# Will this change to a Trainium2 kernel pass its check?

The kernel runs 3 model parts in a row (wavlm, owsm, tinymoe) on the 8 cores of one Trainium2 chip. It is written with Tile and Bass and kept as a source tree under src/, which a build step joins into one file. The check builds it, runs it in the instruction-level simulator with the race detector on, and compares the outputs with a reference. The source before the change passes.

## The change

~~~diff
--- a/src/common/conv.py
+++ b/src/common/conv.py
@@ -1,10 +1,12 @@
-from src.common.hw import ALU
+from src.common.hw import ACT, ALU
 from src.common.mm import mm
 def diagonals(cx, out, columns):
     for j, col in enumerate(columns):
-        cx.nc.vector.tensor_scalar(out[:, j, :], cx.consts.ident[:], col, None, ALU.mult)
         if j % 3 == 2:
+            cx.nc.scalar.activation(out[:, j, :], cx.consts.ident[:], ACT.Copy, scale=col)
             yield
+        else:
+            cx.nc.vector.tensor_scalar(out[:, j, :], cx.consts.ident[:], col, None, ALU.mult)
 def convolve(cx, ps, diag, shifted, start=True):
     taps = diag.shape[1]
     for j in range(taps):
--- a/src/common/norm.py
+++ b/src/common/norm.py
@@ -15,7 +15,7 @@
         self.plan, self.name = plan, name
     def get(self, part):
         return self.plan.fresh(self.name + part)
-def layer_norm(cx, tiles, z, order, count, out, bank, gain=None, bias=None):
+def layer_norm(cx, tiles, z, order, count, out, bank, gain=None, bias=None, parts=None):
     nc = cx.nc
     m, n = z.shape[1], z.shape[2]
     c, sq, r = tiles.get("_c"), tiles.get("_sq"), tiles.get("_r")
@@ -28,7 +28,10 @@
     column_sums(cx, ps[:, 0:n], [sq[:, t, :] for t in order])
     yield
     inverse_root(cx, r[:], ps[:, 0:n], count, cx.consts.eps[:, 0:1])
-    nc.vector.tensor_tensor(out if gain is None else c[:], c[:], over(r[:], m), ALU.mult)
+    dst = out if gain is None else c[:]
+    for first, end, done in parts or [(0, m, lambda: None)]:
+        nc.vector.tensor_tensor(dst[:, first:end, :], c[:, first:end, :], over(r[:], end - first), ALU.mult)
+        done()
     if gain is not None:
         for t in range(m):
             g, b = gain[:, t : t + 1], bias[:, t : t + 1]
--- a/src/owsm/cgmlp.py
+++ b/src/owsm/cgmlp.py
@@ -3,15 +3,19 @@
 from src.common.mm import mm, over
 from src.common.norm import centre, column_sums, inverse_root
 from src.owsm.config import MLP, PAD, SEEN, TOK
-from src.owsm.handover import seen
+from src.owsm.handover import PART, seen
 MINE = MLP // CORES
 def inputs(cx, t, banks):
-    for n, i in enumerate((2, 3, 0, 1)):
-        ps = cx.arena.bank(banks[n % len(banks)], "o_in")[:, 0:TOK]
-        for k in range(SEEN):
-            mm(cx, ps, t.win[:, k, i * P : (i + 1) * P], seen(t, k), start=k == 0, stop=k == SEEN - 1)
+    order = (2, 3, 0, 1)
+    ps = {i: cx.arena.bank(bank, "o_in")[:, 0:TOK] for i, bank in zip(order, banks)}
+    for half in range(2):
+        for i in order:
+            for k in range(PART * half, PART * (half + 1)):
+                mm(cx, ps[i], t.win[:, k, i * P : (i + 1) * P], seen(t, k), start=k == 0, stop=k == SEEN - 1)
+        yield
+    for i in order:
         out = t.val[:, i % 2, :] if i > 1 else t.gate[:, i, 1 : TOK + 1]
-        cx.nc.scalar.activation(out, ps, ACT.Gelu_apprx_tanh, bias=t.bias[:, i : i + 1], scale=1.0)
+        cx.nc.scalar.activation(out, ps[i], ACT.Gelu_apprx_tanh, bias=t.bias[:, i : i + 1], scale=1.0)
 def local_stats(cx, t, bank):
     nc = cx.nc
     sums = cx.arena.bank(bank, "o_vsum")[:, 0:TOK]
--- a/src/owsm/handover.py
+++ b/src/owsm/handover.py
@@ -1,5 +1,6 @@
 from src.common.norm import layer_norm
 from src.owsm.config import D, REPEAT, SEEN
+PART = SEEN // 2
 class Narrow:
     def __init__(self, tiles):
         self.tiles = tiles
@@ -7,9 +8,12 @@
         tile = self.tiles.get(part)
         return tile if part == "_r" else tile[:, 0:SEEN, :]
 def take_over(cx, t, y0T, bank):
-    yield from layer_norm(cx, Narrow(t.norm_x), y0T, REPEAT, D, t.xmine[:], bank)
-    out = t.xh[:].rearrange("p r f n -> p r (f n)")
-    cx.exchange.gather("o_x", out, t.xmine[:].rearrange("p f n -> p (f n)"), "R p f -> S p R f")
+    def send(half):
+        at = slice(PART * half, PART * (half + 1))
+        out = t.xh[:, :, at, :].rearrange("p r f n -> p r (f n)")
+        cx.exchange.gather(f"o_x{half}", out, t.xmine[:, at, :].rearrange("p f n -> p (f n)"), "R p f -> S p R f")
+    parts = [(PART * h, PART * (h + 1), lambda h=h: send(h)) for h in range(2)]
+    yield from layer_norm(cx, Narrow(t.norm_x), y0T, REPEAT, D, t.xmine[:], bank, parts=parts)
 def seen(t, k):
     return t.xh[:, :, k, :]
 
--- a/src/owsm/merge.py
+++ b/src/owsm/merge.py
@@ -13,8 +13,10 @@
 def attention_branch(cx, t, bank):
     return branch(cx, t, bank, t.bo_rows, tiles_of(t, WO, KT // 2), [t.mixes[:, r] for r in range(KT)], 0)
 def gated_branch(cx, t, bank):
-    inputs = [t.gateds[:, r, f] for r in range(KT) for f in range(2)]
-    return branch(cx, t, bank, t.bout_rows, tiles_of(t, WOUT, KT // 2), inputs, HALF)
+    order = [(r, f) for f in range(2) for r in range(KT)]
+    weights = tiles_of(t, WOUT, KT // 2)
+    inputs = [t.gateds[:, r, f] for r, f in order]
+    return branch(cx, t, bank, t.bout_rows, [weights[2 * r + f] for r, f in order], inputs, HALF)
 def smooth(cx, t, branch_no, bank):
     first = branch_no * HALF
     ps = cx.arena.bank(bank, "o_smooth")[:, 0 : HALF * 2 * OWN].rearrange("p (m u n) -> p m u n", m=HALF, u=2)
--- a/src/owsm/mlp.py
+++ b/src/owsm/mlp.py
@@ -34,5 +34,6 @@
 def store(cx, t):
     rows = cx.outs[1][:, :]
     cx.nc.sync.dma_start(out=rows[0:OWN], in_=t.y1[:])
-    cx.nc.sync.dma_start(out=rows[OWN:].rearrange("(c n) d -> c n d", n=OWN), in_=t.y1_all, cond=cx.pid < 1)
+    out = rows[OWN:].rearrange("(c n) d -> n c d", n=OWN)
+    cx.nc.sync.dma_start(out=out, in_=t.y1_all.rearrange("c n d -> n c d"), cond=cx.pid < 1)
 
--- a/src/owsm/windows.py
+++ b/src/owsm/windows.py
@@ -13,10 +13,9 @@
     fill((v, v, v), t.sendm[:], t.parts[:, 0, :])
     out, src = (x[:].rearrange("p r u n -> p r (u n)") for x in (t.mixes, t.sendm))
     cx.exchange.scatter("o_mix", out, src, "R p S f -> S p R f")
-def send_gated(cx, t):
+def send_gated(cx, t, f):
     v, a = cx.nc.vector.tensor_copy, cx.nc.scalar.copy
-    for f in range(2):
-        fill((v, v, v) if f else (a, v, v), t.sendg[:, :, f], t.parts[:, 1 + f, :])
-    out, src = (x[:].rearrange("p r f u n -> p r (f u n)") for x in (t.gateds, t.sendg))
-    cx.exchange.scatter("o_gated", out, src, "R p S f -> S p R f")
+    fill((a, v, v), t.sendg[:, :, f], t.parts[:, 1 + f, :])
+    out, src = (x[:, :, f].rearrange("p r u n -> p r (u n)") for x in (t.gateds, t.sendg))
+    cx.exchange.scatter(f"o_gated{f}", out, src, "R p S f -> S p R f")
 
--- a/src/schedule.py
+++ b/src/schedule.py
@@ -33,7 +33,7 @@
 from src.wavlm.plan import make_plan as w_plan
 ORDERED = {getattr(mybir.EngineType, e) for e in ("PE", "Activation", "DVE", "SP")}
 TRANSFERS = ["w_mix", "w_ffn1_x", "w_ffn1_y", "w_ffn0_x", "w_ffn0_y", "w_y1", "w_y0"]
-TRANSFERS += ["o_x", "o_stats", "o_mix", "o_gated", "o_merge", "o_ffn_x", "o_ffn_y", "o_y1", "t_x", "t_parts"]
+TRANSFERS += ["o_x0", "o_x1", "o_stats", "o_mix", "o_gated0", "o_gated1", "o_merge", "o_ffn_x", "o_ffn_y", "o_y1", "t_x", "t_parts"]
 def run(tc, ins, outs):
     with tc.manual_schedule(engines=ORDERED):
         cx = Ctx(tc, ins, outs)
@@ -70,8 +70,10 @@
     w.pack.turn(7)
     w_qkv.two_heads(cx, w)
     w_qkv.third_head(cx, w)
+    attention = w_attend.attend(cx, w)
+    step(attention)
     w_qkv.values(cx, w)
-    finish(w_attend.attend(cx, w))
+    finish(attention)
     w_attend.send_mix(cx, w)
     w_load.turn_own(cx, w)
     warm(cx, 7, 14)
@@ -87,6 +89,7 @@
     f1 = w_ffn.make_ffn(cx, w, 1, ((0, 5), (6, 7)), (4, 3))
     f1.give_tokens()
     finish(f1.ups(0), zero)
+    prepared = o_prep.prepare(cx, o, 3)
     use(cx, "gelu")
     f1.activate(0)
     f0 = w_ffn.make_ffn(cx, w, 0, ((1, 2), (6, 7)), (2, 3))
@@ -96,7 +99,7 @@
     step(ups)
     cx.stream.after(cx.last_mm)
     o_load.load_qkv(cx, o)
-    finish(ups)
+    finish(ups, prepared)
     f1.activate(1)
     use(cx, "exp")
     finish(f1.downs(1))
@@ -108,7 +111,6 @@
     cx.stream.after(cx.last_mm)
     o_load.load_branches(cx, o)
     t_load.load_past(cx, t, "keys")
-    finish(o_prep.prepare(cx, o, 5))
     weave(last, ups)
     weave(o_hand.take_over(cx, o, w.y0T[:, :, W_OWN + PART :], 0), ups)
     finish(ups)
@@ -124,36 +126,39 @@
     finish(f0.downs(0))
     f0.park(w.parked)
     finish(o_prep.fold_qkv(cx, o, 5))
-    o_cgmlp.inputs(cx, o, (6, 7))
+    finish(o_cgmlp.inputs(cx, o, (6, 7, 0, 1)))
     cx.stream.after(cx.last_mm)
     o_load.load_merge(cx, o)
     o_load.load_ffn(cx, o)
     use(cx, "exp")
-    o_attend.queries_keys(cx, o, (0, 1))
-    weave(o_cgmlp.local_stats(cx, o, 4), o_attend.values(cx, o, (3, 5)))
+    o_attend.queries_keys(cx, o, (2, 3))
+    weave(o_cgmlp.local_stats(cx, o, 4), o_attend.values(cx, o, (5, 6)))
     attention, norm = o_attend.attend(cx, o, 5), o_cgmlp.norm_values(cx, o, (6, 7))
     finish(attention)
     o_win.send_mix(cx, o)
     finish(norm)
-    finish(o_cgmlp.gate(cx, o, (6, 7)))
-    o_win.send_gated(cx, o)
-    keys = t_load.turn_keys(cx, t, (0, 1))
+    cx.stream.after(cx.last_mm)
+    t_load.load_past(cx, t, "vals")
+    gate = o_cgmlp.gate(cx, o, (6, 7))
+    for f in range(2):
+        step(gate)
+        o_win.send_gated(cx, o, f)
+    finish(o_merge.attention_branch(cx, o, 0))
+    o_merge.smooth(cx, o, 0, 1)
+    keys = t_load.turn_keys(cx, t, (4, 5))
     last = w_ffn.last_norm(cx, w, 0, f0, 3)
     weave(last, keys)
-    finish(w_finish.turn_back(cx, w, 1, 4), w_finish.turn_back(cx, w, 0, 5))
-    finish(keys)
-    finish(o_merge.attention_branch(cx, o, 0))
-    o_merge.smooth(cx, o, 0, 1)
     gated = o_merge.gated_branch(cx, o, 2)
     step(gated)
     cx.stream.after(cx.last_mm)
-    t_load.load_past(cx, t, "vals")
     t_load.load_weights(cx, t)
     t_load.load_out(cx, t)
     finish(gated)
     o_merge.smooth(cx, o, 1, 3)
     ready = t_load.prepare(cx, t, (0, 1))
-    weave(o_merge.merge(cx, o, own, (4, 5)), ready)
+    merge = o_merge.merge(cx, o, own, (4, 5))
+    step(merge)
+    finish(w_finish.turn_back(cx, w, 1, 6), w_finish.turn_back(cx, w, 0, 7), keys, merge)
     weave(o_mlp.norm(cx, o, 4), ready)
     use(cx, "silu")
     f = o_mlp.make_ffn(cx, o, ((2,), (3,)), (6, 7))
@@ -182,5 +187,5 @@
     t_finish.project_out(cx, t)
     warm(cx, 7, 12)
     o_mlp.store(cx, o)
-    t_finish.add_up(cx, t, o.y1[0:SEQ, :])
+    t_finish.add_up(cx, t, o.y1T[:, :, 0:SEQ])
 
--- a/src/tinymoe/finish.py
+++ b/src/tinymoe/finish.py
@@ -1,20 +1,28 @@
-from src.common.hw import ALU, P
-from src.common.mm import mm
-from src.tinymoe.config import D, SEQ
+from src.common.hw import BF, CORES, P
+from src.common.mm import add_tiles, mm, transpose_tiles
+from src.tinymoe.config import KT, SEEN, SEQ
 def project_out(cx, t):
-    for n in range(3):
-        at = slice(512 * n, 512 * (n + 1))
-        ps = cx.arena.bank(n, "t_out")[0:SEQ, :]
-        mm(cx, ps, t.mixT2[:], t.wo2[:, at], start=True)
-        mm(cx, ps, t.mixT1[:], t.wo1[:, at], stop=True)
-        (cx.nc.vector.tensor_copy if n % 2 else cx.nc.scalar.copy)(t.parts[0:SEQ, at], ps)
+    ps = cx.arena.bank(0, "t_out")[:, 0 : KT * SEQ].rearrange("p (m n) -> p m n", m=KT)
+    for m in range(KT):
+        at = slice(P * m, P * (m + 1))
+        mm(cx, ps[:, m], t.wo2[:, at], t.mixT2[:], start=m == 0)
+        mm(cx, ps[:, m], t.wo1[:, at], t.mixT1[:], stop=True)
+    cx.nc.vector.tensor_copy(t.parts[:, 0], ps)
     whole = t.parts[:]
-    cx.exchange.to_root("t_parts", whole, lambda r: whole[SEQ * r : SEQ * (r + 1), :], t.parts[0:SEQ, :])
+    cx.exchange.to_root("t_parts", whole, lambda r: whole[:, r], t.parts[:, 0])
 def add_up(cx, t, x):
-    for n in range(3):
-        at = slice(512 * n, 512 * (n + 1))
-        ps = cx.arena.bank(3 + n, "t_sum")[0:SEQ, :]
-        mm(cx, ps, t.sel[:], t.parts[:, at], start=True, stop=True)
-        cx.nc.vector.tensor_tensor(t.y2[:, at], ps, x[:, 512 * (n % 2) : 512 * (n % 2) + 512], ALU.add)
-        cx.nc.sync.dma_start(out=cx.outs[2][:, at], in_=t.y2[:, at])
+    nc = cx.nc
+    ps = cx.arena.bank(1, "t_sum")[:, 0 : KT * SEQ].rearrange("p (m n) -> p m n", m=KT)
+    for r in range(CORES):
+        mm(cx, ps, cx.consts.ident[:], t.parts[:, r], start=r == 0)
+    add_tiles(cx, ps[:, 0:SEEN], x)
+    add_tiles(cx, ps[:, SEEN:KT], x[:, 0 : KT - SEEN], stop=True)
+    nc.vector.tensor_copy(t.y2T[:], ps)
+    halves = KT // 2
+    for h in range(2):
+        rows = cx.arena.bank(2 + h, "t_y2_ps", BF)
+        transpose_tiles(cx, [rows[0:SEQ, i * P : (i + 1) * P] for i in range(halves)], [t.y2T[:, h * halves + i] for i in range(halves)])
+        at = slice(h * halves * P, (h + 1) * halves * P)
+        (nc.vector.tensor_copy if h else nc.scalar.copy)(t.y2[:, at], rows[0:SEQ, 0 : halves * P])
+        nc.sync.dma_start(out=cx.outs[2][:, at], in_=t.y2[:, at])
 
--- a/src/tinymoe/load.py
+++ b/src/tinymoe/load.py
@@ -33,7 +33,6 @@
     ident = cx.consts.ident[0:ROWS, 0:ROWS].rearrange("p (b g) -> p b g", g=GROUP)
     with nc.allow_low_precision("sums of zeros and a one"):
         nc.vector.tensor_reduce(t.mine[:, 0:SEQ], ident, AX.X, ALU.add)
-        nc.vector.tensor_reduce(t.sel[:], cx.consts.ident[:].rearrange("p (r b) -> p b r", b=SEQ), AX.X, ALU.add)
     nc.gpsimd.memset(t.qz[:], 0.0)
     yield
     gains = t.vec.all("g_a")
--- a/src/tinymoe/plan.py
+++ b/src/tinymoe/plan.py
@@ -15,7 +15,6 @@
         wo2=([P, D], BF),
         wo1=([HD, D], BF),
         qz=([P, PAIRS, ROWS], BF),
-        sel=([P, SEQ], BF),
         h=([P, SEEN, SEQ], BF),
         sq=([P, SEEN, SEQ], BF),
         r=([P, SEQ], F32),
@@ -31,9 +30,9 @@
         mixT1=([HD, SEQ], BF),
         mx=([ROWS, 2], F32),
     )
-    t.put(Book("own"), y2=([SEQ, D], BF))
+    t.put(Book("own"), y2=([SEQ, D], BF), y2T=([P, KT, SEQ], BF))
     book = Book("swap", swap_start)
-    t.put(book, hall=([P, CORES, SEEN, SEQ], BF), parts=([P, D], BF))
+    t.put(book, hall=([P, CORES, SEEN, SEQ], BF), parts=([P, CORES, KT, SEQ], BF))
     book = cx.const_book
     t.put(book, cos=([SEQ, 4, HALF], F32), sin=([SEQ, 4, HALF], F32), turn=([SEQ, 2, HALF], BF), mine=([ROWS, P], BF))
     t.__dict__["vec"] = Pack(cx, book, "tvec", 12)
--- a/src/wavlm/finish.py
+++ b/src/wavlm/finish.py
@@ -16,6 +16,7 @@
     q.dma_start(out=head[0:PART], in_=t.y0[0:PART, b, :])
     q.dma_start(out=tail[0:TAIL], in_=t.y0[PART:OWN, b, :])
     root = cx.pid < 1
-    q.dma_start(out=head[PART:].rearrange("(c n) d -> c n d", n=PART), in_=t.y0_all[b][:, 0:PART, :], cond=root)
-    q.dma_start(out=tail[TAIL:].rearrange("(c n) d -> c n d", n=TAIL), in_=t.y0_all[b][:, PART:OWN, :], cond=root)
+    for out, n, at in ((head[PART:], PART, slice(0, PART)), (tail[TAIL:], TAIL, slice(PART, OWN))):
+        src = t.y0_all[b][:, at, :].rearrange("c n d -> n c d")
+        q.dma_start(out=out.rearrange("(c n) d -> n c d", n=n), in_=src, cond=root)
 
--- a/src/wavlm/qkv.py
+++ b/src/wavlm/qkv.py
@@ -14,6 +14,8 @@
     return ps
 def two_heads(cx, t):
     pack = t.pack
+    for s, w in enumerate((t.wq, t.wk)):
+        cx.nc.vector.tensor_copy(t.wqk2[:, :, 64 * s : 64 * s + 64], w[:, :, P:W])
     ps = contract(cx, t, 4, "w_q01", t.wq)
     put_queries(cx, t.q0[0:64], ps[0:64], pack.col("b_q")[0:64])
     put_queries(cx, t.q1[64:128], ps[64:128], pack.col("b_q")[64:128])
@@ -21,14 +23,12 @@
     cx.nc.scalar.activation(t.k01[:], ps[:], ACT.Identity, bias=pack.col("b_k"), scale=1.0)
 def third_head(cx, t):
     pack = t.pack
-    for s, w in enumerate((t.wq, t.wk)):
-        cx.nc.vector.tensor_copy(t.wqk2[:, :, 64 * s : 64 * s + 64], w[:, :, P:W])
     ps = contract(cx, t, 6, "w_qk2", t.wqk2)
     put_queries(cx, t.q2[0:64], ps[0:64], pack.col("b_q", 1)[0:64])
     cx.nc.scalar.activation(t.k2[0:64], ps[64:128, :], ACT.Identity, bias=pack.col("b_k", 1)[0:64], scale=1.0)
 def values(cx, t):
     for i in range(QT):
-        ps = cx.arena.bank(7, "w_v")
+        ps = cx.arena.bank(6 + i % 2, "w_v")
         for k in range(KT):
             mm(cx, ps[:, 0:W], t.xT[:, k, i * P : (i + 1) * P], t.wv[:, k, :], start=k == 0)
         mm(cx, ps[:, 0:W], cx.consts.ones[:], t.bv[:], stop=True)
~~~

## Review

The diff moves bank numbers, generators and exchange names in src/schedule.py, so the order of the whole kernel decides most hazards: banks 6 and 7 in values, banks 0, 1, 6 and 7 in inputs, turn_back, add_up. The question is in which order the unchanged source issues these steps from run() down, and which banks are given to the neighbours.

~~~text
$ cat -n src/schedule.py | sed -n '34,113p'
34	ORDERED = {getattr(mybir.EngineType, e) for e in ("PE", "Activation", "DVE", "SP")}
35	TRANSFERS = ["w_mix", "w_ffn1_x", "w_ffn1_y", "w_ffn0_x", "w_ffn0_y", "w_y1", "w_y0"]
36	TRANSFERS += ["o_x", "o_stats", "o_mix", "o_gated", "o_merge", "o_ffn_x", "o_ffn_y", "o_y1", "t_x", "t_parts"]
37	def run(tc, ins, outs):
38	    with tc.manual_schedule(engines=ORDERED):
39	        cx = Ctx(tc, ins, outs)
40	        w = w_plan(cx)
41	        o = o_plan(cx, w.swap_end, w.after_out, w.after_y0)
42	        t = t_plan(cx, o.swap_end)
43	        open_exchange(cx, w, o, t)
44	        f0 = wavlm(cx, w, o, t)
45	        ready = owsm(cx, w, o, t, f0)
46	        tinymoe(cx, w, o, t, ready)
47	    cx.close()
48	def open_exchange(cx, w, o, t):
49	    dram = cx.nc.dram_tensor
50	    y0 = [dram(f"y0_block{b}", [CORES - 1, W_OWN, W_D], BF) for b in range(2)]
51	    w.__dict__["y0_all"] = [y[:, :, :] for y in y0]
52	    o.__dict__["y1_all"] = dram("y1_rows", [CORES - 1, O_OWN, O_D], BF)[:, :, :]
53	    cx.nc.gpsimd.memset(t.parts[:], 0.0)
54	    tiles = [w.got, w.peer0, w.peer1, w.back0, w.back1, o.xh, o.stats, o.mixes, o.gateds, o.back, o.hpeer, o.fback, t.hall, t.parts]
55	    cx.exchange = Exchange(cx, [x[:] for x in tiles] + w.y0_all + [o.y1_all], TRANSFERS)
56	def wavlm(cx, w, o, t):
57	    warm(cx, 7, 10)
58	    w_load.load_inputs(cx, w)
59	    w_load.clear(cx, w)
60	    w_load.load_vectors(cx, w)
61	    w_load.load_bias(cx, w)
62	    use(cx, "exp")
63	    w_load.load_own(cx, w)
64	    w_load.load_weights(cx, w)
65	    w_load.load_rows(cx, w)
66	    o_load.load_vectors(cx, o)
67	    t_load.load_vectors(cx, t)
68	    o_prep.clear(cx, o)
69	    w_load.turn_tokens(cx, w)
70	    w.pack.turn(7)
71	    w_qkv.two_heads(cx, w)
72	    w_qkv.third_head(cx, w)
73	    w_qkv.values(cx, w)
74	    finish(w_attend.attend(cx, w))
75	    w_attend.send_mix(cx, w)
76	    w_load.turn_own(cx, w)
77	    warm(cx, 7, 14)
78	    cx.stream.after(w_attend.take_mix(cx, w))
79	    o_load.load_first(cx, o)
80	    o_load.load_bias(cx, o)
81	    one, zero = w_out.out_proj(cx, w, 1, 3, 4), w_out.out_proj(cx, w, 0, 1, 2)
82	    step(one, 3)
83	    step(zero)
84	    step(one)
85	    step(zero)
86	    finish(one)
87	    f1 = w_ffn.make_ffn(cx, w, 1, ((0, 5), (6, 7)), (4, 3))
88	    f1.give_tokens()
89	    finish(f1.ups(0), zero)
90	    use(cx, "gelu")
91	    f1.activate(0)
92	    f0 = w_ffn.make_ffn(cx, w, 0, ((1, 2), (6, 7)), (2, 3))
93	    f0.give_tokens()
94	    ups = f1.ups(1)
95	    finish(f0.ups(0))
96	    step(ups)
97	    cx.stream.after(cx.last_mm)
98	    o_load.load_qkv(cx, o)
99	    finish(ups)
100	    f1.activate(1)
101	    use(cx, "exp")
102	    finish(f1.downs(1))
103	    f1.give_sums()
104	    finish(f1.downs(0))
105	    ups = f0.ups(1)
106	    last = w_ffn.last_norm(cx, w, 1, f1, 0)
107	    step(last)
108	    cx.stream.after(cx.last_mm)
109	    o_load.load_branches(cx, o)
110	    t_load.load_past(cx, t, "keys")
111	    finish(o_prep.prepare(cx, o, 5))
112	    weave(last, ups)
113	    weave(o_hand.take_over(cx, o, w.y0T[:, :, W_OWN + PART :], 0), ups)
~~~

Lines 37 to 113 gave the order of run() and wavlm(): values stands before attend at 73 and 74, prepare with bank 5 at 111. They end before the owsm hunk and tinymoe(). Open hazards so far: bank 6 and 7 reuse in values, an early prepare at bank 3, and t.parts memset at 53. The question is what stands around inputs, send_gated, turn_back and add_up in the remaining lines.

~~~text
$ cat -n src/schedule.py | sed -n '113,190p'
113	    weave(o_hand.take_over(cx, o, w.y0T[:, :, W_OWN + PART :], 0), ups)
114	    finish(ups)
115	    return f0
116	def owsm(cx, w, o, t, f0):
117	    own = w.y0T[:, :, W_OWN + PART :]
118	    use(cx, "gelu")
119	    f0.activate(0)
120	    f0.activate(1)
121	    finish(o_prep.fold_inputs(cx, o, 4))
122	    finish(f0.downs(1))
123	    f0.give_sums()
124	    finish(f0.downs(0))
125	    f0.park(w.parked)
126	    finish(o_prep.fold_qkv(cx, o, 5))
127	    o_cgmlp.inputs(cx, o, (6, 7))
128	    cx.stream.after(cx.last_mm)
129	    o_load.load_merge(cx, o)
130	    o_load.load_ffn(cx, o)
131	    use(cx, "exp")
132	    o_attend.queries_keys(cx, o, (0, 1))
133	    weave(o_cgmlp.local_stats(cx, o, 4), o_attend.values(cx, o, (3, 5)))
134	    attention, norm = o_attend.attend(cx, o, 5), o_cgmlp.norm_values(cx, o, (6, 7))
135	    finish(attention)
136	    o_win.send_mix(cx, o)
137	    finish(norm)
138	    finish(o_cgmlp.gate(cx, o, (6, 7)))
139	    o_win.send_gated(cx, o)
140	    keys = t_load.turn_keys(cx, t, (0, 1))
141	    last = w_ffn.last_norm(cx, w, 0, f0, 3)
142	    weave(last, keys)
143	    finish(w_finish.turn_back(cx, w, 1, 4), w_finish.turn_back(cx, w, 0, 5))
144	    finish(keys)
145	    finish(o_merge.attention_branch(cx, o, 0))
146	    o_merge.smooth(cx, o, 0, 1)
147	    gated = o_merge.gated_branch(cx, o, 2)
148	    step(gated)
149	    cx.stream.after(cx.last_mm)
150	    t_load.load_past(cx, t, "vals")
151	    t_load.load_weights(cx, t)
152	    t_load.load_out(cx, t)
153	    finish(gated)
154	    o_merge.smooth(cx, o, 1, 3)
155	    ready = t_load.prepare(cx, t, (0, 1))
156	    weave(o_merge.merge(cx, o, own, (4, 5)), ready)
157	    weave(o_mlp.norm(cx, o, 4), ready)
158	    use(cx, "silu")
159	    f = o_mlp.make_ffn(cx, o, ((2,), (3,)), (6, 7))
160	    f.give_tokens()
161	    finish(f.ups(0))
162	    f.activate(0)
163	    step(ready, 3)
164	    finish(f.ups(1))
165	    f.activate(1)
166	    finish(f.downs(1))
167	    f.give_sums()
168	    use(cx, "exp")
169	    finish(f.downs(0))
170	    step(ready, 3)
171	    cx.nc.scalar.copy(o.y1T[:], f.finish())
172	    w_finish.store(cx, w, 1)
173	    w_finish.store(cx, w, 0)
174	    return ready
175	def tinymoe(cx, w, o, t, ready):
176	    t_qkv.norm_input(cx, t, o.y1T[:, :, 0:SEQ])
177	    o_mlp.turn_back(cx, o, 6)
178	    finish(ready)
179	    warm(cx, 7, 12)
180	    t_qkv.project_new(cx, t)
181	    t_attend.attend(cx, t)
182	    t_finish.project_out(cx, t)
183	    warm(cx, 7, 12)
184	    o_mlp.store(cx, o)
185	    t_finish.add_up(cx, t, o.y1[0:SEQ, :])
~~~

Lines 116 to 185 show load_past vals at 150, after the first step of gated_branch; the change puts it before gate, and o.y1T is written at 171 before add_up reads it. Open hazards: the memory under the vals load, keys tiles interleaved with merge. The diff touches src/tinymoe/load.py, so the question is what load_past and turn_keys write.

~~~text
$ cat -n src/tinymoe/load.py | sed -n '1,80p'
1	from src.common.hw import ALU, AX, BF, P
2	from src.common.mm import transpose_tiles
3	from src.tinymoe.config import GROUP, HALF, HD, KT, PAIRS, PAST, QW, ROWS, SCALE, SEEN, SEQ, ST
4	def load_vectors(cx, t):
5	    t.vec.add("g_a", cx.ins["tinymoe_g_a"][:])
6	    loads = list(t.vec.loads)
7	    for i, key in enumerate(("cos", "sin")):
8	        loads.append((t.turn[:, i, :], cx.ins["tinymoe_" + key][:, :].to_broadcast([SEQ, HALF])))
9	    cx.stream.load([t.vec.tiles.rows[:], t.turn[:]], loads)
10	def load_past(cx, t, name):
11	    past = cx.ins[f"tinymoe_{name[0]}_past"][:, :, :, :].rearrange("b o (p s) e -> p (b o) (s e)", p=P)
12	    tile = getattr(t, name)
13	    flat = tile[:].rearrange("p b s e -> p b (s e)")
14	    cx.stream.load([tile[:]], [(flat[:, b : b + 4, :], past[:, b : b + 4, :]) for b in range(0, SEQ, 4)])
15	def load_weights(cx, t):
16	    pairs, at = [], 0
17	    for key, n in (("q", QW), ("k", HD), ("v", HD)):
18	        w = cx.ins["tinymoe_w_" + key][:, :].rearrange("(k p) n -> p k n", p=P)
19	        pairs += [(t.w[:, k : k + 6, at : at + n], w[:, k : k + 6, :]) for k in (0, 6)]
20	        at += n
21	    cx.stream.load([t.w[:]], pairs)
22	def load_out(cx, t):
23	    wo = cx.ins["tinymoe_w_o"]
24	    cx.stream.load([t.wo2[:], t.wo1[:]], [(t.wo2[:], wo[0:P, :]), (t.wo1[:], wo[P:QW, :])])
25	def prepare(cx, t, banks):
26	    nc = cx.nc
27	    t.vec.turn(banks[0])
28	    for i, tile in enumerate((t.cos, t.sin)):
29	        for j in range(4):
30	            nc.vector.tensor_scalar(tile[:, j, :], t.turn[:, i, :], SCALE if j < GROUP else 1.0, None, ALU.mult)
31	    yield
32	    nc.gpsimd.memset(t.mine[:], 0.0)
33	    ident = cx.consts.ident[0:ROWS, 0:ROWS].rearrange("p (b g) -> p b g", g=GROUP)
34	    with nc.allow_low_precision("sums of zeros and a one"):
35	        nc.vector.tensor_reduce(t.mine[:, 0:SEQ], ident, AX.X, ALU.add)
36	        nc.vector.tensor_reduce(t.sel[:], cx.consts.ident[:].rearrange("p (r b) -> p b r", b=SEQ), AX.X, ALU.add)
37	    nc.gpsimd.memset(t.qz[:], 0.0)
38	    yield
39	    gains = t.vec.all("g_a")
40	    for k in range(KT):
41	        nc.vector.tensor_scalar(t.w[:, k, :], t.w[:, k, :], gains[:, k : k + 1], None, ALU.mult)
42	        if k % 4 == 3:
43	            yield
44	    nc.vector.tensor_tensor(t.w[:, 0:4, :], t.w[:, 0:4, :], t.w[:, SEEN:KT, :], ALU.add)
45	    yield
46	def turn_keys(cx, t, banks):
47	    for p in range(PAIRS):
48	        ps = cx.arena.bank(banks[p % 2], "t_keysT_ps", BF)
49	        for half in range(2):
50	            out = ps[64 * half : 64 * half + 64]
51	            transpose_tiles(cx, [out[:, s * P : (s + 1) * P] for s in range(ST)], [t.keys[:, 2 * p + half, s, :] for s in range(ST)])
52	        (cx.nc.vector.tensor_copy if p % 2 else cx.nc.scalar.copy)(t.keysT[:, p, 0:PAST], ps[:, 0:PAST])
53	        yield
~~~

Lines 10 to 14 load vals through cx.stream; lines 46 to 53 show turn_keys taking banks[p % 2] in each of its PAIRS rounds and yielding after each. The diff gives keys banks (4, 5) and finishes it together with a merge that was stepped once with (4, 5) too. The question is whether merge in src/owsm/merge.py holds its banks over a yield and uses them afterwards.

~~~text
$ cat -n src/owsm/merge.py | sed -n '1,60p'
1	from src.common.conv import convolve
2	from src.common.hw import P
3	from src.common.mm import add_tiles, bias_rows, mm, project, run
4	from src.owsm.config import HALF, KT, OWN, WIDE
5	from src.owsm.plan import MERGE, WO, WOUT
6	def tiles_of(t, names, per):
7	    return [getattr(t, n)[:, k, :] for n in names for k in range(per)]
8	def branch(cx, t, bank, rows, weights, inputs, first):
9	    ps = cx.arena.bank(bank, "o_branch")[:, 0 : HALF * 2 * WIDE].rearrange("p (m u n) -> p m u n", m=HALF, u=2)
10	    mm(cx, ps, rows[:], t.edge[:], start=True)
11	    yield from project(cx, ps, weights, inputs, HALF, each=16)
12	    cx.nc.scalar.copy(t.pair[:, first : first + HALF], ps)
13	def attention_branch(cx, t, bank):
14	    return branch(cx, t, bank, t.bo_rows, tiles_of(t, WO, KT // 2), [t.mixes[:, r] for r in range(KT)], 0)
15	def gated_branch(cx, t, bank):
16	    inputs = [t.gateds[:, r, f] for r in range(KT) for f in range(2)]
17	    return branch(cx, t, bank, t.bout_rows, tiles_of(t, WOUT, KT // 2), inputs, HALF)
18	def smooth(cx, t, branch_no, bank):
19	    first = branch_no * HALF
20	    ps = cx.arena.bank(bank, "o_smooth")[:, 0 : HALF * 2 * OWN].rearrange("p (m u n) -> p m u n", m=HALF, u=2)
21	    for i in range(HALF):
22	        convolve(cx, ps[:, i], t.mdiag[:, first + i], lambda j: t.pair[:, first + i, :, j : j + OWN], start=i == 0)
23	    cx.nc.vector.tensor_copy(t.m[:, first : first + HALF], ps)
24	def merge(cx, t, xown, banks):
25	    weights = tiles_of(t, MERGE, HALF)
26	    ps = cx.arena.bank(banks[0], "o_merge")[:, 0 : KT * OWN].rearrange("p (m n) -> p m n", m=KT)
27	    run(project(cx, ps, weights, [t.m[:, k, 1, :] for k in range(KT)], KT, first=True))
28	    cx.nc.vector.tensor_copy(t.part[:], ps)
29	    cx.exchange.swap("o_merge", t.back[:], t.part[:])
30	    ps = cx.arena.bank(banks[1], "o_merge")[:, 0 : KT * OWN].rearrange("p (m n) -> p m n", m=KT)
31	    bias_rows(cx, ps, t.mb_rows, 0, KT, OWN)
32	    add_tiles(cx, ps[:, 0:6, :], xown)
33	    add_tiles(cx, ps[:, 6:8, :], xown[:, 0:2, :])
34	    run(project(cx, ps, weights, [t.m[:, k, 0, :] for k in range(KT)], KT, last=False))
35	    yield
36	    add_tiles(cx, ps, t.back[:], stop=True)
37	    cx.nc.scalar.copy(t.x2[:], ps)
~~~

Lines 30 to 37 show that merge keeps banks[1], bank 5 under name ps, open over the yield at 35 and adds into it at 36. With keys on (4, 5) a key round may take bank 5 in between. The diff calls cx.arena.bank in many places, so the question is whether arena.bank in src/common/arena.py makes a second taker wait for a release, or reuses the memory.

~~~text
$ cat -n src/common/arena.py | sed -n '1,80p'
1	from contextlib import ExitStack
2	from dataclasses import dataclass
3	from concourse import bass
4	from src.common.hw import BANK, F32, P, size_of
5	KB = 1024
6	SIZES = {
7	    "const": 9.5,
8	    "swap": 24.25,
9	    "attn": 54,
10	    "ffn": 37,
11	    "work": 22,
12	    "mid": 46,
13	    "own": 15.25,
14	}
15	REGIONS, _at = {}, 0
16	for _name, _kb in SIZES.items():
17	    REGIONS[_name] = (int(_at * KB), int(_kb * KB))
18	    _at += _kb
19	class Book:
20	    def __init__(self, region, start=0):
21	        self.base, self.size = REGIONS[region]
22	        self.at, self.region = start, region
23	    def take(self, shape, dtype):
24	        n = size_of(dtype)
25	        for d in shape[1:]:
26	            n *= d
27	        n = -(-n // 32) * 32
28	        here = self.at
29	        self.at += n
30	        assert self.at <= self.size, f"region {self.region}: {self.at} of {self.size} bytes"
31	        return self.base + here
32	@dataclass
33	class Slot:
34	    offset: int
35	    shape: tuple
36	    dtype: object
37	class Arena:
38	    def __init__(self, tc):
39	        self.tc, self.stack = tc, ExitStack()
40	        self.sbuf = self.stack.enter_context(tc.tile_pool(name="arena", bufs=1))
41	        self.psum = self.stack.enter_context(tc.tile_pool(name="banks", bufs=1, space=bass.MemoryType.PSUM))
42	    def tile(self, slot, name):
43	        return self.sbuf.tile(list(slot.shape), slot.dtype, name=name, offset=slot.offset)
44	    def bank(self, i, name, dtype=F32, banks=1):
45	        cols = banks * BANK // size_of(dtype)
46	        return self.psum.tile([P, cols], dtype, name=name, offset=i * BANK)
47	    def close(self):
48	        self.stack.close()
49	class Plan:
50	    def __init__(self, arena, prefix):
51	        self.__dict__.update(arena=arena, prefix=prefix, slots={})
52	    def put(self, book, **tiles):
53	        for name, (shape, dtype) in tiles.items():
54	            self.slots[name] = Slot(book.take(shape, dtype), shape, dtype)
55	    def fresh(self, name):
56	        return self.arena.tile(self.slots[name], self.prefix + name)
57	    def __getattr__(self, name):
58	        if name not in self.slots:
59	            raise AttributeError(name)
60	        self.__dict__[name] = self.fresh(name)
61	        return self.__dict__[name]
~~~

Lines 44 to 46 place each bank as a psum tile at offset i * BANK, so the second taker of bank 5 is a new tile on the same bytes; merge's bank is still open at that point. Whether a key round lands on bank 5 there depends on how finish, weave and step take turns. The question is where those helpers, last_norm and turn_back are defined.

~~~text
$ grep -rnE 'def (weave|finish|step|run|last_norm|turn_back|norm_in|column_sums|transpose_tiles|project|gate|inputs|layer_norm)\b|^PAIRS|^SEQ\b|PAIRS =|SEQ =|SEQ, |next\(|yield' src/common
src/common/mm.py:16:def project(cx, out, weights, inputs, m_tiles, first=False, last=True, each=None):
src/common/mm.py:23:                yield
src/common/mm.py:24:def run(stage):
src/common/mm.py:27:def transpose_tiles(cx, out, tiles):
src/common/pair_ffn.py:40:            yield from project(self.cx, ps, [w[:, at] for w in self.up], [x[:, k, :] for k in range(len(self.up))], count, each=each)
src/common/pair_ffn.py:53:        yield from project(self.cx, ps, self.down, hid, kt, first=side == 1, last=side == 1, each=each)
src/common/pair_ffn.py:63:    def finish(self):
src/common/norm.py:3:def column_sums(cx, out, tiles):
src/common/norm.py:18:def layer_norm(cx, tiles, z, order, count, out, bank, gain=None, bias=None):
src/common/norm.py:24:    yield
src/common/norm.py:29:    yield
src/common/norm.py:39:    yield
src/common/weave.py:3:def step(stage, chunks=1):
src/common/weave.py:5:        next(stage, None)
src/common/weave.py:6:def finish(*stages):
src/common/weave.py:10:def weave(main, *fillers):
src/common/weave.py:15:                next(queue[0])
src/common/conv.py:7:            yield
src/common/attention.py:54:        yield
~~~

The grep pointed to step, finish and weave in src/common/weave.py at lines 3, 6 and 10, and to layer_norm in src/common/norm.py with yields at 24, 29 and 39; last_norm, turn_back and PAIRS lie outside src/common, so they were not shown. The question is in what order finish and weave advance their stages, which decides which bank a key round takes while merge is open.

~~~text
$ cat -n src/common/weave.py | sed -n '1,30p'
1	from src.common.hw import P
2	from src.common.mm import mm
3	def step(stage, chunks=1):
4	    for _ in range(chunks):
5	        next(stage, None)
6	def finish(*stages):
7	    for stage in stages:
8	        for _ in stage:
9	            pass
10	def weave(main, *fillers):
11	    queue = list(fillers)
12	    for _ in main:
13	        while queue:
14	            try:
15	                next(queue[0])
16	                break
17	            except StopIteration:
18	                queue.pop(0)
19	def warm(cx, bank, n):
20	    ps = cx.arena.bank(bank, "warm")
21	    z = cx.consts.zeros
22	    for _ in range(n):
23	        mm(cx, ps[:], z[:, 0:P], z[:], start=True, stop=True)
~~~

Lines 6 to 17 of weave.py answer the order: finish drains its stages one after another, so in the changed source all remaining key rounds precede the second half of merge, and weave(last, keys) advances keys once per yield of last. How many rounds are left depends on PAIRS and on the yields of last_norm. The question is what PAIRS is and where last_norm is defined in src.

~~~text
$ grep -rnE '^PAIRS|^[A-Z, ]*(PAIRS|SEQ|GROUP)[A-Z, ]* = |def last_norm|def turn_back|layer_norm\(|turn_keys|t\.keysT|t_keysT|last_norm\(' src
src/tinymoe/config.py:1:D, SEQ, PAST, HD, GROUP = 1536, 16, 512, 64, 3
src/tinymoe/config.py:8:PAIRS = SEQ // 2
src/tinymoe/attend.py:10:        mm(cx, both[0:ROWS, cut:PAST], t.qz[:, p, :], t.keysT[:, p, 0:cut], start=p == 0, stop=p == PAIRS - 1)
src/tinymoe/attend.py:12:        mm(cx, both[0:ROWS, PAST : PAST + cut + 1], t.qz[:, p, :], t.keysT[:, p, cut : PAST + 1], start=p == 0, stop=p == PAIRS - 1)
src/tinymoe/load.py:46:def turn_keys(cx, t, banks):
src/tinymoe/load.py:48:        ps = cx.arena.bank(banks[p % 2], "t_keysT_ps", BF)
src/tinymoe/load.py:52:        (cx.nc.vector.tensor_copy if p % 2 else cx.nc.scalar.copy)(t.keysT[:, p, 0:PAST], ps[:, 0:PAST])
src/tinymoe/qkv.py:43:        nc.vector.tensor_copy(t.keysT[rows, :, PAST : PAST + 1], heads[rows, :, GROUP : GROUP + 1, half])
src/wavlm/finish.py:4:def turn_back(cx, t, b, bank):
src/wavlm/ffn.py:26:def last_norm(cx, t, b, f, norm_bank):
src/wavlm/ffn.py:33:    yield from layer_norm(cx, getattr(t, f"norm{b}"), post[:], range(KT), D, out, norm_bank, t.pack.all("g_m"), t.pack.all("b_m"))
src/wavlm/out_proj.py:19:    yield from layer_norm(cx, getattr(t, f"norm{b}"), pre[:], range(KT), D, x[:], norm_bank, t.pack.all("g_a"), t.pack.all("b_a"))
src/schedule.py:106:    last = w_ffn.last_norm(cx, w, 1, f1, 0)
src/schedule.py:140:    keys = t_load.turn_keys(cx, t, (0, 1))
src/schedule.py:141:    last = w_ffn.last_norm(cx, w, 0, f0, 3)
src/common/norm.py:18:def layer_norm(cx, tiles, z, order, count, out, bank, gain=None, bias=None):
src/owsm/handover.py:10:    yield from layer_norm(cx, Narrow(t.norm_x), y0T, REPEAT, D, t.xmine[:], bank)
src/owsm/mlp.py:28:    return layer_norm(cx, t.norm_x, t.x2[:], range(KT), D, t.h[:], bank, t.vec.all("g_m"), t.vec.all("b_m"))
src/owsm/mlp.py:29:def turn_back(cx, t, bank):
~~~

The grep answered: SEQ is 16, so PAIRS is 8, and last_norm at src/wavlm/ffn.py:26-33 passes gains to layer_norm. Rounds 1, 3, 5 and 7 take bank 5. If the yield at src/common/norm.py:39 lies in a loop over tiles, all eight rounds may be spent in the weave. The question is whether it lies inside that loop, and how many yields one pass gives.

~~~text
$ cat -n src/common/norm.py | sed -n '1,42p'
1	from src.common.hw import ACT, ALU, BF, F32, P
2	from src.common.mm import mm, over
3	def column_sums(cx, out, tiles):
4	    for i, t in enumerate(tiles):
5	        mm(cx, out, cx.consts.ones[:], t, start=i == 0, stop=i == len(tiles) - 1)
6	def centre(cx, out, z, sums, count):
7	    m = z.shape[1]
8	    cx.nc.vector.scalar_tensor_tensor(out, over(sums, m), -1.0 / count, z, ALU.mult, ALU.add)
9	def inverse_root(cx, out, sums, count, eps):
10	    cx.nc.scalar.activation(out, sums, ACT.Ln, bias=eps, scale=1.0 / count)
11	    cx.nc.scalar.activation(out, out, ACT.Exp, scale=-0.5)
12	class NormTiles:
13	    def __init__(self, plan, book, name, m, n):
14	        plan.put(book, **{name + "_c": ([P, m, n], BF), name + "_sq": ([P, m, n], BF), name + "_r": ([P, n], F32)})
15	        self.plan, self.name = plan, name
16	    def get(self, part):
17	        return self.plan.fresh(self.name + part)
18	def layer_norm(cx, tiles, z, order, count, out, bank, gain=None, bias=None):
19	    nc = cx.nc
20	    m, n = z.shape[1], z.shape[2]
21	    c, sq, r = tiles.get("_c"), tiles.get("_sq"), tiles.get("_r")
22	    ps = cx.arena.bank(bank, "ln_sums")
23	    column_sums(cx, ps[:, 0:n], [z[:, t, :] for t in order])
24	    yield
25	    centre(cx, c[:], z, ps[:, 0:n], count)
26	    nc.vector.tensor_tensor(sq[:], c[:], c[:], ALU.mult)
27	    ps = cx.arena.bank(bank, "ln_vars")
28	    column_sums(cx, ps[:, 0:n], [sq[:, t, :] for t in order])
29	    yield
30	    inverse_root(cx, r[:], ps[:, 0:n], count, cx.consts.eps[:, 0:1])
31	    nc.vector.tensor_tensor(out if gain is None else c[:], c[:], over(r[:], m), ALU.mult)
32	    if gain is not None:
33	        for t in range(m):
34	            g, b = gain[:, t : t + 1], bias[:, t : t + 1]
35	            if t % 2:
36	                nc.scalar.activation(out[:, t, :], c[:, t, :], ACT.Identity, bias=b, scale=g)
37	            else:
38	                nc.vector.tensor_scalar(out[:, t, :], c[:, t, :], g, b, ALU.mult, ALU.add)
39	    yield
~~~

Line 39 stands outside the for loop of lines 33 to 38, so layer_norm yields three times, at 24, 29 and 39. The grep put last_norm at src/wavlm/ffn.py:26-33, where yields of its own could spend more key rounds. The question is how many yields stand there before or after the yield from at 33.

~~~text
$ cat -n src/wavlm/ffn.py | sed -n '20,48p'
20	        down_rows=t.bdown_rows,
21	        act=ACT.Gelu_apprx_tanh,
22	        up_banks=up_banks,
23	        down_banks=down_banks,
24	        copy=cx.nc.vector.tensor_copy,
25	    )
26	def last_norm(cx, t, b, f, norm_bank):
27	    post = getattr(t, f"post{b}")
28	    if f.parked is None:
29	        cx.nc.scalar.copy(post[:], f.finish())
30	    else:
31	        f.finish_parked(post[:])
32	    out = t.y0T[:, :, b * OWN : (b + 1) * OWN]
33	    yield from layer_norm(cx, getattr(t, f"norm{b}"), post[:], range(KT), D, out, norm_bank, t.pack.all("g_m"), t.pack.all("b_m"))
~~~

No yield stands outside line 33, so last_norm gives three turns: rounds 0, 1 and 2 of keys are spent in the weave, and rounds 3 to 7 run between the two halves of merge; round 3 takes bank 5. What remains is what a second psum tile at a fixed offset does to the older one that is still used later. The question is which lines of docs describe tile release, waiting and deadlock.

~~~text
$ grep -rnE '[Dd]eadlock|releas[a-z]+.*(tile|slot|offset|overlap)|(overlap|offset).*(tile|slot|pool|releas)|manual_schedule|use.after.(free|release)' docs
(library or docs, not printed)
~~~

The grep pointed to docs/trainium-docs/programming-models/02-tile.md: line 48 says that a tile placed by offset= is not written before the last use of the tiles that were written before it on those bytes, and line 206 that, in a manual_schedule region, an instruction whose pool slot is freed by nothing but a later-written instruction of its own engine stops the compile with a deadlock. The question is whether lines 44 to 64 make the new tile wait also for accesses of the older tile that are written later in the program.

~~~text
$ cat -n docs/trainium-docs/programming-models/02-tile.md | sed -n '44,66p'
(library or docs, not printed)
~~~

Line 48 answers: a placed tile's first write waits for the last use of the older tile on its bytes, so uses written later likely count too. Key round 3 therefore likely waits for merge's uses at lines 36 and 37, which the change writes behind it. Not traced, so left open: the vals load, the exchange's counts, banks 6 and 7 in turn_back and values. Does the check end in that cycle?

## Verdict

1. The change gives turn_keys banks (4, 5), steps merge once, also on (4, 5), then calls finish(turn_back, turn_back, keys, merge).
2. Before, turn_keys used banks (0, 1) and was finished at src/schedule.py:144, ahead of merge at 156, so no key round stood between merge's halves.
3. step(merge) runs src/owsm/merge.py:26-35: the tile of banks[1], bank 5, is accumulated and left open at the yield. Lines 36 and 37 add t.back and read it.
4. weave.py:10-17 gives one key round per yield of last_norm. norm.py:24, 29, 39 and ffn.py:33 give three. PAIRS is 16 // 2 = 8, so rounds 0 to 2 are spent and 3 to 7 remain.
5. finish (weave.py:6-9) drains keys wholly before merge. Round 3 takes banks[3 % 2], bank 5 (load.py:48), at the offset of merge's open tile (arena.py:46).
6. The Tile page, line 48, makes the first write of round 3 wait for the last use of merge's tile. That needs merge.py:36, likely matmuls on PE, written behind round 3's transposes. PE is in ORDERED (schedule.py:34), so it keeps the written order: a cycle, which the compile likely refuses as a deadlock. Line 206 states this for a slot freed by nothing but a later instruction of the same engine; here the last use, line 37, is a scalar copy behind line 36.
7. Open, not traced: the early vals load, exchange counts, the split gathers, banks in values and turn_back, the t.parts layout. These weigh less, since the build likely stops first.

Forecast: deadlock.

## The check

~~~text
tile_stack_wavlm_owsm_tinymoe.py: 42 modules, 1743 lines
E   concourse.bass_interp.DeadlockException: Deadlock detected!
E   Tile t_keysT_ps_3934 (needed by I-3935, InstMatmult from src/common/mm.py:28) is waiting for a slot of tag 'offset=10240 bytes=2048 bufs=1 align_bytes=32' of pool 'banks' (bufs=1); all of that tag's slots are held by o_merge_3591.
E   If the tiles on a line above must be live at the same time, raise bufs= for their tag or give some of them another tag.
E   If tiles on the same bytes must be live at the same time, give one of them other bytes, for example with offset= or a larger ring window.
Core 0 deadlocked waiting for tile slot t_keysT_ps_3934 (space=PSUM, bytes=262144, tag=Some("offset=10240 bytes=2048 bufs=1 align_bytes=32_banks_100")) in I-3935
(cores stuck: [0]; every core's waits and its program are in check.log)
1 failed
~~~

## Finding the cause

The check names t_keysT_ps waiting at offset 10240, bank 5 at 2048 bytes each, for o_merge: round 3 against merge's open tile. A cure could move keys off banks 4 and 5; then no other open tile may lie on the banks chosen. The question is which banks the changed src/schedule.py gives from the gate to the end of owsm.

~~~text
$ cat -n src/schedule.py | sed -n '126,182p'
126	    finish(f0.downs(0))
127	    f0.park(w.parked)
128	    finish(o_prep.fold_qkv(cx, o, 5))
129	    finish(o_cgmlp.inputs(cx, o, (6, 7, 0, 1)))
130	    cx.stream.after(cx.last_mm)
131	    o_load.load_merge(cx, o)
132	    o_load.load_ffn(cx, o)
133	    use(cx, "exp")
134	    o_attend.queries_keys(cx, o, (2, 3))
135	    weave(o_cgmlp.local_stats(cx, o, 4), o_attend.values(cx, o, (5, 6)))
136	    attention, norm = o_attend.attend(cx, o, 5), o_cgmlp.norm_values(cx, o, (6, 7))
137	    finish(attention)
138	    o_win.send_mix(cx, o)
139	    finish(norm)
140	    cx.stream.after(cx.last_mm)
141	    t_load.load_past(cx, t, "vals")
142	    gate = o_cgmlp.gate(cx, o, (6, 7))
143	    for f in range(2):
144	        step(gate)
145	        o_win.send_gated(cx, o, f)
146	    finish(o_merge.attention_branch(cx, o, 0))
147	    o_merge.smooth(cx, o, 0, 1)
148	    keys = t_load.turn_keys(cx, t, (4, 5))
149	    last = w_ffn.last_norm(cx, w, 0, f0, 3)
150	    weave(last, keys)
151	    gated = o_merge.gated_branch(cx, o, 2)
152	    step(gated)
153	    cx.stream.after(cx.last_mm)
154	    t_load.load_weights(cx, t)
155	    t_load.load_out(cx, t)
156	    finish(gated)
157	    o_merge.smooth(cx, o, 1, 3)
158	    ready = t_load.prepare(cx, t, (0, 1))
159	    merge = o_merge.merge(cx, o, own, (4, 5))
160	    step(merge)
161	    finish(w_finish.turn_back(cx, w, 1, 6), w_finish.turn_back(cx, w, 0, 7), keys, merge)
162	    weave(o_mlp.norm(cx, o, 4), ready)
163	    use(cx, "silu")
164	    f = o_mlp.make_ffn(cx, o, ((2,), (3,)), (6, 7))
165	    f.give_tokens()
166	    finish(f.ups(0))
167	    f.activate(0)
168	    step(ready, 3)
169	    finish(f.ups(1))
170	    f.activate(1)
171	    finish(f.downs(1))
172	    f.give_sums()
173	    use(cx, "exp")
174	    finish(f.downs(0))
175	    step(ready, 3)
176	    cx.nc.scalar.copy(o.y1T[:], f.finish())
177	    w_finish.store(cx, w, 1)
178	    w_finish.store(cx, w, 0)
179	    return ready
180	def tinymoe(cx, w, o, t, ready):
181	    t_qkv.norm_input(cx, t, o.y1T[:, :, 0:SEQ])
182	    o_mlp.turn_back(cx, o, 6)
~~~

The earlier lines show merge's bank 5 tile open over its yield, and in the same finish both turn_backs, on banks 6 and 7, are drained before keys goes on. The question is what src/wavlm/finish.py does with its bank and whether it yields with a tile open.

~~~text
$ cat -n src/wavlm/finish.py | sed -n '1,23p'
1	from src.common.hw import BF, CORES
2	from src.common.mm import transpose_tiles
3	from src.wavlm.config import BLOCK, D, KT, OWN, PART, TAIL
4	def turn_back(cx, t, b, bank):
5	    ps = cx.arena.bank(bank, "w_y0_ps", BF)
6	    at = slice(b * OWN, (b + 1) * OWN)
7	    transpose_tiles(cx, [ps[0:OWN, k * 128 : (k + 1) * 128] for k in range(KT)], [t.y0T[:, k, at] for k in range(KT)])
8	    yield
9	    cx.nc.vector.tensor_copy(t.y0[:, b, :], ps[0:OWN, 0:D])
10	    whole = t.y0_all[b]
11	    cx.exchange.to_root(f"w_y{b}", whole, lambda r: whole[r - 1], t.y0[:, b, :])
12	def store(cx, t, b):
13	    rows = cx.outs[0][BLOCK * b : BLOCK * (b + 1), :]
14	    head, tail = rows[0 : CORES * PART], rows[CORES * PART :]
15	    q = cx.nc.sync
16	    q.dma_start(out=head[0:PART], in_=t.y0[0:PART, b, :])
17	    q.dma_start(out=tail[0:TAIL], in_=t.y0[PART:OWN, b, :])
18	    root = cx.pid < 1
19	    for out, n, at in ((head[PART:], PART, slice(0, PART)), (tail[TAIL:], TAIL, slice(PART, OWN))):
20	        src = t.y0_all[b][:, at, :].rearrange("c n d -> n c d")
21	        q.dma_start(out=out.rearrange("(c n) d -> n c d", n=n), in_=src, cond=root)
~~~

The change steps gate twice in src/schedule.py with no finish behind it, and its banks 6 and 7 are taken again by turn_back. The question is whether gate in src/owsm/cgmlp.py ends its use of each bank before the yield, and how many yields it has.

~~~text
$ cat -n src/owsm/cgmlp.py | sed -n '1,70p'
1	from src.common.conv import convolve
2	from src.common.hw import ACT, ALU, CORES, P
3	from src.common.mm import mm, over
4	from src.common.norm import centre, column_sums, inverse_root
5	from src.owsm.config import MLP, PAD, SEEN, TOK
6	from src.owsm.handover import PART, seen
7	MINE = MLP // CORES
8	def inputs(cx, t, banks):
9	    order = (2, 3, 0, 1)
10	    ps = {i: cx.arena.bank(bank, "o_in")[:, 0:TOK] for i, bank in zip(order, banks)}
11	    for half in range(2):
12	        for i in order:
13	            for k in range(PART * half, PART * (half + 1)):
14	                mm(cx, ps[i], t.win[:, k, i * P : (i + 1) * P], seen(t, k), start=k == 0, stop=k == SEEN - 1)
15	        yield
16	    for i in order:
17	        out = t.val[:, i % 2, :] if i > 1 else t.gate[:, i, 1 : TOK + 1]
18	        cx.nc.scalar.activation(out, ps[i], ACT.Gelu_apprx_tanh, bias=t.bias[:, i : i + 1], scale=1.0)
19	def local_stats(cx, t, bank):
20	    nc = cx.nc
21	    sums = cx.arena.bank(bank, "o_vsum")[:, 0:TOK]
22	    column_sums(cx, sums, [t.val[:, f, :] for f in range(2)])
23	    yield
24	    centre(cx, t.dev[:], t.val[:], sums, MINE)
25	    nc.scalar.copy(t.stat[:, 0, :], sums[0:1, :])
26	    nc.vector.tensor_tensor(t.dev[:], t.dev[:], t.dev[:], ALU.mult)
27	    squares = cx.arena.bank(bank, "o_vsq")[:, 0:TOK]
28	    column_sums(cx, squares, [t.dev[:, f, :] for f in range(2)])
29	    yield
30	    s, q = t.stat[:, 0, :], t.stat[:, 1, :]
31	    nc.vector.scalar_tensor_tensor(q, s, 1.0 / MINE, s, ALU.mult, ALU.mult)
32	    nc.vector.tensor_tensor(q, q, squares[0:1, :], ALU.add)
33	    cx.exchange.gather("o_stats", *(x[:].rearrange("r s n -> r (s n)") for x in (t.stats, t.stat)), "R o f -> S (R o) f")
34	def norm_values(cx, t, banks):
35	    nc = cx.nc
36	    total, squares = (cx.arena.bank(b, "o_vtotal")[:, 0:TOK] for b in banks)
37	    for i, ps in enumerate((total, squares)):
38	        mm(cx, ps, cx.consts.ones8[:], t.stats[:, i, :], start=True, stop=True)
39	    yield
40	    nc.scalar.copy(t.root[:], total)
41	    centre(cx, t.dev[:], t.val[:], total, MLP)
42	    nc.vector.scalar_tensor_tensor(t.root[:], total, 1.0 / MLP, t.root[:], ALU.mult, ALU.mult)
43	    nc.vector.tensor_tensor(t.root[:], squares, t.root[:], ALU.subtract)
44	    yield
45	    inverse_root(cx, t.root[:], t.root[:], MLP, cx.consts.eps[:, 0:1])
46	    nc.vector.tensor_tensor(t.dev[:], t.dev[:], over(t.root[:], 2), ALU.mult)
47	    for f in range(2):
48	        out = t.norm[:, f, PAD : PAD + TOK]
49	        nc.vector.tensor_scalar(out, t.dev[:, f, :], t.vec.col("g_s", f), t.vec.col("b_s", f), ALU.mult, ALU.add)
50	    yield
51	def gate(cx, t, banks):
52	    for f in range(2):
53	        ps = cx.arena.bank(banks[f], "o_conv")[:, 0:TOK]
54	        convolve(cx, ps, t.diag[:, f], lambda j: t.norm[:, f, j : j + TOK])
55	        at = slice(1, TOK + 1)
56	        cx.nc.vector.tensor_tensor(t.parts[:, 1 + f, at], t.gate[:, f, at], ps, ALU.mult)
57	        yield
~~~

Gate yields twice with each bank consumed at line 56 before its yield, and turn_back's tiles end at its line 9, so banks 0 and 1 look free while merge is open; prepare, also on (0, 1), first runs after merge. Left open was the earlier vals load. The question is which region and offset src/tinymoe/plan.py gives vals, keys and keysT.

~~~text
$ cat -n src/tinymoe/plan.py | sed -n '1,45p'
1	from src.common.arena import Book, Plan
2	from src.common.hw import BF, CORES, F32, P
3	from src.common.pack import Pack
4	from src.tinymoe.config import D, HALF, HD, KT, PAIRS, PAST, ROWS, SEEN, SEQ, ST, W
5	def make_plan(cx, swap_start):
6	    t = Plan(cx.arena, "t_")
7	    t.put(Book("attn"), keys=([P, SEQ, ST, HD], BF))
8	    book = Book("mid")
9	    t.put(book, vals=([P, SEQ, ST, HD], BF))
10	    book = Book("mid", 14 * 1024)
11	    t.put(
12	        book,
13	        keysT=([P, PAIRS, PAST + 2], BF),
14	        w=([P, KT, W], BF),
15	        wo2=([P, D], BF),
16	        wo1=([HD, D], BF),
17	        qz=([P, PAIRS, ROWS], BF),
18	        h=([P, SEEN, SEQ], BF),
19	        sq=([P, SEEN, SEQ], BF),
20	        r=([P, SEQ], F32),
21	        rot=([SEQ, 4, 2, HD], BF),
22	        t0=([SEQ, 4, HALF], F32),
23	        t1=([SEQ, 4, HALF], F32),
24	        vnew=([SEQ, HD], BF),
25	        prob=([ROWS, PAST + 2], BF),
26	        pnew=([ROWS, 1], F32),
27	        ext=([ROWS, P], BF),
28	        probT=([P, ST + 1, ROWS], BF),
29	        mixT2=([P, SEQ], BF),
30	        mixT1=([HD, SEQ], BF),
31	        mx=([ROWS, 2], F32),
32	    )
33	    t.put(Book("own"), y2=([SEQ, D], BF), y2T=([P, KT, SEQ], BF))
34	    book = Book("swap", swap_start)
35	    t.put(book, hall=([P, CORES, SEEN, SEQ], BF), parts=([P, CORES, KT, SEQ], BF))
36	    book = cx.const_book
37	    t.put(book, cos=([SEQ, 4, HALF], F32), sin=([SEQ, 4, HALF], F32), turn=([SEQ, 2, HALF], BF), mine=([ROWS, P], BF))
38	    t.__dict__["vec"] = Pack(cx, book, "tvec", 12)
39	    return t
~~~

The vals load now stands ahead of gate, last_norm and turn_back, so a tile those still use on the same bytes could hold that load back. The question is which Book regions and start offsets the plans in src declare.

~~~text
$ grep -rnE 'Book\(|\.at\b|swap_end|after_out|after_y0' src
src/tinymoe/plan.py:7:    t.put(Book("attn"), keys=([P, SEQ, ST, HD], BF))
src/tinymoe/plan.py:8:    book = Book("mid")
src/tinymoe/plan.py:10:    book = Book("mid", 14 * 1024)
src/tinymoe/plan.py:33:    t.put(Book("own"), y2=([SEQ, D], BF), y2T=([P, KT, SEQ], BF))
src/tinymoe/plan.py:34:    book = Book("swap", swap_start)
src/wavlm/plan.py:10:    book = Book("attn")
src/wavlm/plan.py:20:    keep(t, "after_out", book.at)
src/wavlm/plan.py:39:    mark = book.at
src/wavlm/plan.py:41:    book.at = mark
src/wavlm/plan.py:44:    book = Book("mid")
src/wavlm/plan.py:47:    book = Book("ffn")
src/wavlm/plan.py:50:    book = Book("work")
src/wavlm/plan.py:52:    keep(t, "after_y0", book.at)
src/wavlm/plan.py:66:    book = Book("swap")
src/wavlm/plan.py:70:    keep(t, "swap_end", book.at)
src/schedule.py:41:        o = o_plan(cx, w.swap_end, w.after_out, w.after_y0)
src/schedule.py:42:        t = t_plan(cx, o.swap_end)
src/common/ctx.py:9:        self.const_book = Book("const")
src/common/arena.py:22:        self.at, self.region = start, region
src/common/arena.py:28:        here = self.at
src/common/arena.py:29:        self.at += n
src/common/arena.py:30:        assert self.at <= self.size, f"region {self.region}: {self.at} of {self.size} bytes"
src/common/pack.py:6:        self.cx, self.rows, self.at, self.where, self.name = cx, rows, 0, {}, name
src/common/pack.py:12:        n, raw, at = vector.shape[0], self.tiles.rows, self.at
src/common/pack.py:18:        self.at += full + (rest > 0)
src/common/pack.py:19:        assert self.at <= self.rows, self.name
src/common/pack.py:20:        self.where[key] = (at, self.at - at)
src/common/pack.py:25:        nc.vector.tensor_copy(self.tiles.cols[:, : self.at], ps[:, : self.at])
src/owsm/plan.py:14:    book = Book("mid")
src/owsm/plan.py:36:    t.put(Book("attn", attn_start), toep32=([32, HEADS, SPAN + 96], BF))
src/owsm/plan.py:37:    book = Book("attn", attn_start)
src/owsm/plan.py:40:    book = Book("ffn")
src/owsm/plan.py:43:    book = Book("own")
src/owsm/plan.py:56:    t.put(Book("own", 2 * HALF * MERGE_TAPS * P * 2), stat=([1, 2, TOK], F32))
src/owsm/plan.py:57:    book = Book("work", work_start)
src/owsm/plan.py:65:    book = Book("swap", swap_start)
src/owsm/plan.py:76:    keep("swap_end", book.at)
~~~

vals stands at the start of region mid and keysT 14 * 1024 bytes above it; src/owsm/plan.py:14 opens a book on mid as well. The question is which tiles of that book lie under vals and under keysT.

~~~text
$ cat -n src/owsm/plan.py | sed -n '1,78p'
1	from src.common.arena import Book, Plan
2	from src.common.hw import BF, CORES, F32, P
3	from src.common.norm import NormTiles
4	from src.common.pack import Pack
5	from src.owsm.config import D, HALF, HEADS, HID, KT, MERGE_TAPS, OWN, PAD, QT, SEEN, SPAN, TAPS, TOK, WIDE
6	WO = ["wo0", "wo1"]
7	WOUT = ["wout0", "wout1", "wout2", "wout3"]
8	MERGE = ["merge0", "merge1"]
9	UP = ["up0", "up1"]
10	DOWN = ["down0", "down1"]
11	def make_plan(cx, swap_start, attn_start, work_start):
12	    t = Plan(cx.arena, "o_")
13	    keep = t.__dict__.__setitem__
14	    book = Book("mid")
15	    t.put(
16	        book,
17	        wqkv=([P, KT, 3 * P], BF),
18	        win=([P, KT, 4 * P], BF),
19	        toep=([P, HEADS, SPAN], BF),
20	        xmine=([P, SEEN, OWN], BF),
21	        q0=([P, TOK], BF),
22	        q1=([P, TOK], BF),
23	        k=([P, TOK], BF),
24	        vT=([P, TOK], BF),
25	        v=([P, QT, P], BF),
26	        gate=([P, 2, TOK + 2], BF),
27	        val=([P, 2, TOK], BF),
28	        dev=([P, 2, TOK], BF),
29	        root=([P, TOK], F32),
30	        norm=([P, 2, TOK + 2 * PAD], BF),
31	        diag=([P, 2, TAPS, P], BF),
32	        parts=([P, 3, TOK + 2], BF),
33	    )
34	    t.put(book, **{f"prob{i}": ([P, TOK], BF) for i in range(3)})
35	    t.put(book, **{f"probT{i}": ([P, QT, P], BF) for i in range(3)})
36	    t.put(Book("attn", attn_start), toep32=([32, HEADS, SPAN + 96], BF))
37	    book = Book("attn", attn_start)
38	    t.put(book, **{n: ([P, KT // 2, D // 2], BF) for n in WO + WOUT})
39	    t.put(book, **{n: ([P, HALF, D], BF) for n in MERGE})
40	    book = Book("ffn")
41	    t.put(book, **{n: ([P, KT // 2, HID // 2], BF) for n in UP})
42	    t.put(book, **{n: ([P, KT // 2, D], BF) for n in DOWN})
43	    book = Book("own")
44	    t.put(
45	        book,
46	        mdiag=([P, 2 * HALF, MERGE_TAPS, P], BF),
47	        part=([P, KT, OWN], BF),
48	        x2=([P, KT, OWN], BF),
49	        h=([P, KT, OWN], BF),
50	        hid=([P, KT, 2, OWN], BF),
51	        fpart=([P, KT, OWN], BF),
52	        y1T=([P, KT, OWN], BF),
53	    )
54	    keep("norm_x", NormTiles(t, book, "nx", KT, OWN))
55	    t.put(book, y1=([OWN, D], BF))
56	    t.put(Book("own", 2 * HALF * MERGE_TAPS * P * 2), stat=([1, 2, TOK], F32))
57	    book = Book("work", work_start)
58	    t.put(
59	        book,
60	        sendm=([P, CORES, 2, WIDE], BF),
61	        sendg=([P, CORES, 2, 2, WIDE], BF),
62	        pair=([P, 2 * HALF, 2, WIDE], BF),
63	        m=([P, 2 * HALF, 2, OWN], BF),
64	    )
65	    book = Book("swap", swap_start)
66	    t.put(
67	        book,
68	        xh=([P, CORES, SEEN, OWN], BF),
69	        stats=([CORES, 2, TOK], F32),
70	        mixes=([P, CORES, 2, WIDE], BF),
71	        gateds=([P, CORES, 2, 2, WIDE], BF),
72	        back=([P, KT, OWN], BF),
73	        hpeer=([P, KT, OWN], BF),
74	        fback=([P, KT, OWN], BF),
75	    )
76	    keep("swap_end", book.at)
77	    book = cx.const_book
78	    t.put(
~~~

src/wavlm/plan.py:44 places a book on mid too, under the same bytes. The question is which tiles it holds.

~~~text
$ cat -n src/wavlm/plan.py | sed -n '8,72p'
8	def make_plan(cx):
9	    t = Plan(cx.arena, "w_")
10	    book = Book("attn")
11	    t.put(
12	        book,
13	        wo2=([P, 4, D], BF),
14	        wo1=([P, 2, D], BF),
15	        own=([P, D], BF),
16	        ownT=([P, KT, 2 * OWN], BF),
17	        mixT2=([P, QT, P], BF),
18	        mixT1=([P, QT, 2, 2, PART], BF),
19	    )
20	    keep(t, "after_out", book.at)
21	    t.put(
22	        book,
23	        xT=([P, KT, BLOCK], BF),
24	        wq=([P, KT, W], BF),
25	        wk=([P, KT, W], BF),
26	        wv=([P, KT, W], BF),
27	        wqk2=([P, KT, P], BF),
28	        q0=([P, BLOCK], BF),
29	        q1=([P, BLOCK], BF),
30	        q2=([P, BLOCK], BF),
31	        k01=([P, BLOCK], BF),
32	        k2=([P, BLOCK], BF),
33	        v=([P, QT, W], BF),
34	        bv=([P, W], BF),
35	        head=([P, HEADS, BLOCK], BF),
36	        tail=([P, HEADS, SPAN], BF),
37	        send=([P, QT, W], BF),
38	    )
39	    mark = book.at
40	    t.put(book, **{f"x{i}_": ([P, D], BF) for i in range(QT)})
41	    book.at = mark
42	    t.put(book, **{f"prob{i}": ([P, BLOCK], BF) for i in range(3)})
43	    t.put(book, **{f"probT{i}": ([P, QT, P], BF) for i in range(3)})
44	    book = Book("mid")
45	    t.put(book, head32=([32, HEADS, BLOCK + 96], BF), tail32=([32, HEADS, SPAN + 6 * TAIL], BF))
46	    keep(t, "x", [t.fresh(f"x{i}_") for i in range(QT)])
47	    book = Book("ffn")
48	    t.put(book, **{name: ([P, 2, HID // 2], BF) for name in UP})
49	    t.put(book, **{name: ([P, 4, D], BF) for name in DOWN})
50	    book = Book("work")
51	    t.put(book, y0T=([P, KT, 2 * OWN], BF), y0=([OWN, 2, D], BF))
52	    keep(t, "after_y0", book.at)
53	    for b in "10":
54	        t.put(
55	            book,
56	            **{
57	                "pre" + b: ([P, KT, OWN], BF),
58	                "x" + b: ([P, KT, OWN], BF),
59	                "hid" + b: ([P, HT, 2, OWN], BF),
60	                "part" + b: ([P, KT, OWN], BF),
61	                "post" + b: ([P, KT, OWN], BF),
62	            },
63	        )
64	        keep(t, "norm" + b, NormTiles(t, book, "n" + b, KT, OWN))
65	    t.put(book, parked=([P, KT, OWN], F32))
66	    book = Book("swap")
67	    t.put(book, got=([P, QT, W], BF))
68	    for b in "01":
69	        t.put(book, **{"peer" + b: ([P, KT, OWN], BF), "back" + b: ([P, KT, OWN], BF)})
70	    keep(t, "swap_end", book.at)
71	    book = cx.const_book
72	    t.put(
~~~

The plans answered: vals lies on wqkv and win, whose last readers likely come before the load, and the named cycle needs none of them. Banks 0 and 1 stand free between smooth at line 147 and prepare, which first runs at line 162. Does the check pass once merge takes banks 0 and 1 and the key rounds keep 4 and 5?

The message says that t_keysT_ps, needed by a transpose, waits for bank 5 (offset 10240 is 5 times 2048) held by o_merge. In src/schedule.py:160 step(merge) runs to the yield at src/owsm/merge.py:35, with banks[1], bank 5, still accumulating. Line 161 then drains both turn_backs and all remaining keys before merge resumes. last_norm's three yields spent rounds 0 to 2, so rounds 3 to 7 follow, and round 3 takes banks[1], bank 5 as well. Its first write waits for merge's last use, the scalar copy at merge.py:37, which follows the add at line 36; both are written behind that round. The pair (4, 5) given to turn_keys at line 148, together with the move of keys into the finish at line 161, set it off.

~~~diff
--- a/src/schedule.py
+++ b/src/schedule.py
@@ -156,7 +156,7 @@
     finish(gated)
     o_merge.smooth(cx, o, 1, 3)
     ready = t_load.prepare(cx, t, (0, 1))
-    merge = o_merge.merge(cx, o, own, (4, 5))
+    merge = o_merge.merge(cx, o, own, (0, 1))
     step(merge)
     finish(w_finish.turn_back(cx, w, 1, 6), w_finish.turn_back(cx, w, 0, 7), keys, merge)
     weave(o_mlp.norm(cx, o, 4), ready)
~~~

The build likely orders everything: merge stays open on bank 1, the key rounds use banks 4 and 5, turn_back uses 6 and 7, and prepare reaches bank 0 only after merge. The check then likely passes, with the exchange counts and the early vals load as the parts least examined.

~~~text
tile_stack_wavlm_owsm_tinymoe.py: 42 modules, 1743 lines
Relative error of output 0 in the simulator: 5.339e-03
Relative error of output 1 in the simulator: 7.684e-03
Relative error of output 2 in the simulator: 8.363e-03
1 passed
~~~

## Why

The build stopped in Tile's scheduler: t_keysT_ps waited for the slot at offset 10240, bank 5, held by o_merge. In the changed src/schedule.py, step(merge) ran to the yield at src/owsm/merge.py:35, with the tile of banks[1], bank 5, still to be used at lines 36 and 37. finish then drained the remaining key rounds before merge; three had gone in the weave with last_norm, so round 3 came next and took bank 5, ahead of those uses in the written order. Giving merge banks (0, 1), the single edit, made the check pass with key rounds still on (4, 5).

In these runs, key rounds written between merge's two halves failed when one took the bank merge held open, and passed when none did; in the source before, all were written before merge began.

Read before the verdict: src/schedule.py:34-113, src/schedule.py:113-190, src/tinymoe/load.py:1-80, src/owsm/merge.py:1-60, src/common/arena.py:1-80, src/common/weave.py:1-30, src/common/norm.py:1-42, src/wavlm/ffn.py:20-48, docs/trainium-docs/programming-models/02-tile.md:44-66.
